# Will this change to a Trainium2 kernel pass its check?

The kernel runs 3 model parts in a row (bertl, olmo1, exaone) on the 8 cores of one Trainium2 chip. It is written with Tile and Bass and kept as a source tree under src/, which a build step joins into one file. The check builds it, runs it in the instruction-level simulator with the race detector on, and compares the outputs with a reference. The source before the change passes.

## The change

~~~diff
--- a/src/bertl/attn.py
+++ b/src/bertl/attn.py
@@ -5,10 +5,14 @@
 def scores(k, s, h):
     q, key, st = (k.sb[f"b.{n}.{s}"] for n in ("q", "k", "st"))
     part = slice(h * HD, (h + 1) * HD)
+    rows = [st[:, h * 3 + i, :] for i in range(3)]
     for i in range(3):
         ps = k.bank("sc", (T,))
         k.mm(ps[:], q[part, i * P : (i + 1) * P], key[part, :], True, True)
-        softmax.rows(k, k.sb[f"b.p{h}{i}.{s}"][:], ps[:], st[:, h * 3 + i, :])
+        softmax.top(k, ps[:], rows[i])
+        softmax.weigh(k, k.sb[f"b.p{h}{i}.{s}"][:], ps[:], rows[i])
+    for i in range(3):
+        softmax.divide(k, k.sb[f"b.p{h}{i}.{s}"][:], rows[i])
 def mix(k, s, h):
     v, out, pT = k.sb[f"b.v.{s}"], k.sb[f"b.mix.{s}"], k.sb[f"b.pT{h}.{s}"]
     part = slice(h * HD, (h + 1) * HD)
--- a/src/bertl/chain.py
+++ b/src/bertl/chain.py
@@ -5,15 +5,15 @@
     def step(name, run, cost, wait=0.0, **kw):
         return Step(f"b.{name}.{s}", lambda k: run(k, s), cost, wait, **kw)
     return [
-        step("flip", inp.flip, 2.8, 0.6),
-        step("q", qkv.q, 1.6, 0.6, needs=("vectors",)),
-        step("k", qkv.key, 1.6, 0.6),
+        step("flip", inp.flip, 3.2, 0.6),
+        step("q", qkv.q, 2.0, 0.6, needs=("vectors",)),
+        step("k", qkv.key, 1.9, 0.6),
         step("sc0", lambda k, s: attn.scores(k, s, 0), 0.6),
         step("v", qkv.v, 1.6, 0.3),
         step("sc1", lambda k, s: attn.scores(k, s, 1), 0.6, 0.7),
         step("own", inp.flip_own, 0.3),
-        step("mix0", lambda k, s: attn.mix(k, s, 0), 1.6, 0.6),
-        step("mix1", lambda k, s: attn.mix(k, s, 1), 1.6, 7.0),
+        step("mix0", lambda k, s: attn.mix(k, s, 0), 2.2, 0.6),
+        step("mix1", lambda k, s: attn.mix(k, s, 1), 2.2, 7.0),
         step("o", norm.project, 2.8, 0.8),
         step("ln1m", norm.ln1_mean, 0.4, 1.6),
         step("ln1v", norm.ln1_var, 0.4, 10.0),
@@ -24,5 +24,5 @@
         step("ln2v", norm.ln2_var, 0.4, 3.0),
     ]
 def tail(s):
-    return [Step(f"b.out.{s}", lambda k: out.out(k, s), 0.7, 0.0, needs=(f"b.ln2v.{s}", {"A": "o.g3.B", "B": "o.g4.B"}[s]))]
+    return [Step(f"b.out.{s}", lambda k: out.out(k, s), 0.7, 25.0, needs=(f"b.ln2v.{s}", "e.qkv"))]
 
--- a/src/bertl/inp.py
+++ b/src/bertl/inp.py
@@ -1,18 +1,16 @@
 import concourse.bass as bass
 from src.bertl.config import CORES, HEAD, KT, OWN, T, TAIL
 from src.common.types import BF, P
-ROWS = 2 * OWN
-def parts(k, s):
+TILES = T // P
+def load(k, s):
     x, t = k.ins["bertl_x"], k.sb[f"b.xtok.{s}"]
+    at = 0 if s == "A" else T
+    k.stream.load(f"b.xtok.{s}", (t[:], x[at : at + T, :].rearrange("(i p) d -> p i d", p=P)))
+def owned(s, xT, ps):
     if s == "B":
-        return [(t[:], x[T:, :].rearrange("(i p) d -> p i d", p=ROWS))]
-    head = x[: CORES * HEAD, :].rearrange("(i c t) d -> c t i d", c=2, t=HEAD)
-    tail = x[CORES * HEAD : T, :].rearrange("(i c t) d -> c t i d", c=2, t=TAIL)
-    out = []
-    for c in range(2):
-        out.append((t[c * OWN : c * OWN + HEAD], head[c]))
-        out.append((t[c * OWN + HEAD : (c + 1) * OWN], tail[c]))
-    return out
+        return [(xT, ps)]
+    slots, head = xT.rearrange("p (c t) -> p c t", c=CORES), CORES * HEAD
+    return [(slots[:, :, :HEAD], ps[:, :head].rearrange("p (c t) -> p c t", c=CORES)), (slots[:, :, HEAD:], ps[:, head:].rearrange("p (c t) -> p c t", c=CORES))]
 def own(k):
     x, pid = k.ins["bertl_x"], k.nc.gpsimd.partition_id()
     k.nc.gpsimd.dma_start(out=k.sb["b.xo.B"][:], in_=x[bass.ds(pid * OWN + T, OWN), :])
@@ -22,9 +20,11 @@
     t, xT = k.sb[f"b.xtok.{s}"], k.sb[f"b.xT.{s}"]
     for kt in range(KT):
         ps = k.bank("tr", (T,), BF)
-        for i in range(T // ROWS):
-            k.flip(ps[:, i * ROWS : (i + 1) * ROWS], t[:, i, kt::KT])
-        k.copy(xT[:, kt, :], ps[:])
+        for i in range(TILES):
+            k.flip(ps[:, i * P : (i + 1) * P], t[:, i, kt::KT])
+        k.turn ^= 1
+        for dst, src in owned(s, xT[:, kt, :], ps[:]):
+            k.copy(dst, src, "vs"[k.turn])
 def flip_own(k, s):
     ps = k.bank("tr", (KT, OWN), BF)
     for kt in range(KT):
--- a/src/bertl/load.py
+++ b/src/bertl/load.py
@@ -6,9 +6,9 @@
 def first(k, streams):
     w = k.sb["b.wqkv"]
     one, two = streams
-    k.stream.load(f"b.xtok.{one}", *inp.parts(k, one))
+    inp.load(k, one)
     k.stream.load("b.wqkv", *((w[:, i, :, :], k.ins[f"bertl_w_{n}"].rearrange("(p kt) n -> p kt n", p=P)) for i, n in enumerate("qkv")))
-    k.stream.load(f"b.xtok.{two}", *inp.parts(k, two))
+    inp.load(k, two)
 def second(k):
     for buf, name in (("b.wo", "w_o"), ("b.wup", "w_up"), ("b.wdn", "w_down")):
         k.stream.load(buf, (k.sb[buf][:], rows(k, name)))
--- a/src/bertl/plan.py
+++ b/src/bertl/plan.py
@@ -12,7 +12,7 @@
         def add(name, free, dtype, first, last, rows=P):
             at = lambda x: x if x == "start" or "." in x else f"b.{x}.{s}"
             out.append(Buf(f"b.{name}.{s}", free, dtype, at(first), at(last), rows))
-        add("xtok", (4, KT * P), BF, "start", "flip", 96)
+        add("xtok", (T // P, KT * P), BF, "start", "flip")
         add("xT", (KT, T), BF, "flip", "v")
         add("xo", (KT * P,), BF, "start", "own", OWN)
         add("xown", (KT, OWN), BF, "own", "o")
--- a/src/common/softmax.py
+++ b/src/common/softmax.py
@@ -1,12 +1,12 @@
 from src.common.types import ACT, ALU, AX
-def rows(k, out, ps, st, scale=None):
+def top(k, ps, st, scale=None):
     nc = k.nc
     nc.vector.tensor_reduce(out=st[:, 0:1], in_=ps, axis=AX.X, op=ALU.max, negate=True)
-    top = st[:, 0:1]
     if scale is not None:
-        nc.vector.tensor_scalar(out=st[:, 1:2], in0=top, scalar1=scale, scalar2=None, op0=ALU.mult)
-        top = st[:, 1:2]
-    k.act(out=out, in_=ps, func=ACT.Exp, bias=top, scale=1.0 if scale is None else scale, accum_out=st[:, 2:3])
-    nc.vector.reciprocal(out=st[:, 3:4], in_=st[:, 2:3])
-    nc.vector.tensor_scalar(out=out, in0=out, scalar1=st[:, 3:4], scalar2=None, op0=ALU.mult)
+        nc.vector.tensor_scalar(out=st[:, 0:1], in0=st[:, 0:1], scalar1=scale, scalar2=None, op0=ALU.mult)
+def weigh(k, out, ps, st, scale=None):
+    k.act(out=out, in_=ps, func=ACT.Exp, bias=st[:, 0:1], scale=1.0 if scale is None else scale, accum_out=st[:, 1:2])
+def divide(k, out, st):
+    k.nc.vector.reciprocal(out=st[:, 2:3], in_=st[:, 1:2])
+    k.nc.vector.tensor_scalar(out=out, in0=out, scalar1=st[:, 2:3], scalar2=None, op0=ALU.mult)
 
--- a/src/common/stream.py
+++ b/src/common/stream.py
@@ -4,12 +4,12 @@
     def __init__(self, k):
         self.k, self.turn, self.gate = k, 0, None
         self.sems = [k.tc.alloc_semaphore(f"stream{i}") for i in range(DEPTH)]
-    def load(self, name, *parts):
+    def load(self, name, *parts, queue=None):
         k, sem = self.k, self.sems[self.turn % DEPTH]
         self.turn += 1
         with k.tc.tile_critical(name=f"load_{name.replace('.', '_')}", done={(sem, 16 * len(parts)): [k.sb[name]]}) as section:
             for dst, src in parts:
-                k.nc.sync.dma_start(out=dst, in_=src).then_inc(sem, 16)
+                (queue or k.nc.sync).dma_start(out=dst, in_=src).then_inc(sem, 16)
         if self.gate is not None:
             order.after(k.tc, section, self.gate)
 
--- a/src/common/vectors.py
+++ b/src/common/vectors.py
@@ -13,7 +13,7 @@
         k.vectors[n] = (at, count)
         at += count
     assert at <= P
-    k.stream.load("c.rows", *parts)
+    k.stream.load("c.rows", *parts, queue=k.nc.scalar)
 def flip(k):
     ps = k.bank("tr", (P,), BF)
     k.flip(ps[:], k.sb["c.rows"][:])
--- a/src/olmo1/attn.py
+++ b/src/olmo1/attn.py
@@ -3,12 +3,17 @@
 from src.olmo1.config import FIRST, SCALE, TOKENS
 def scores(k, s, h):
     q, key, st = k.sb[f"o.q.{s}"], k.sb["o.k"], k.sb[f"o.st.{s}"]
+    done = []
     for i in range(TOKENS[s] // P):
         n = FIRST[s] + (i + 1) * P
-        ps = k.bank("sc", (4 * P,))
+        ps, row = k.bank("sc", (4 * P,)), st[:, h * 3 + i, :]
         k.mm(ps[:, :n], q[:, h, i * P : (i + 1) * P], key[:, h, :n], True, False)
         k.mm(ps[:, n - P : n], k.sb["c.ident"][:], k.sb["c.causal"][:], False, True)
-        softmax.rows(k, k.sb[f"o.p{h}{i}.{s}"][:, :n], ps[:, :n], st[:, h * 3 + i, :], SCALE)
+        softmax.top(k, ps[:, :n], row, SCALE)
+        done.append((k.sb[f"o.p{h}{i}.{s}"][:, :n], row))
+        softmax.weigh(k, done[-1][0], ps[:, :n], row, SCALE)
+    for p, row in done:
+        softmax.divide(k, p, row)
 def mix(k, s, h):
     v, pT, base, tiles = k.sb["o.v"], k.sb[f"o.pT{h}.{s}"], FIRST[s] // P, TOKENS[s] // P
     for i in range(tiles):
--- a/src/olmo1/chain.py
+++ b/src/olmo1/chain.py
@@ -28,7 +28,7 @@
     steps += [step(f"down{m}", at(mlp.down, m), "down", wait=(7.0, 9.0)[n] if m == KT - 1 else None) for m in range(KT)]
     return steps + [step("out", out.out)]
 def tail(s):
-    return [Step(f"o.tok.{s}", lambda k: out.tokens(k, s), COST["tok"]["AB".index(s)], needs=(f"o.out.{s}",))]
+    return [Step(f"o.tok.{s}", lambda k: out.tokens(k, s), COST["tok"]["AB".index(s)], 22.0, needs=(f"o.out.{s}", "e.qT"))]
 def tables():
     return [Step("o.tables", load.tables, 0.6, 1.4)]
 
--- a/src/order.py
+++ b/src/order.py
@@ -1,16 +1,16 @@
 ORDER = """
-b.flip.A vectors b.q.A b.flip.B b.k.A b.q.B b.sc0.A b.v.A b.sc1.A b.k.B b.own.A b.mix0.A b.sc0.B b.mix1.A b.v.B
-b.sc1.B b.own.B b.mix0.B b.mix1.B b.o.A b.ln1m.A b.ln1v.A b.o.B e.flip0 b.ln1m.B e.flip1 b.ln1v.B e.flip2 e.flip3
-b.up0.A b.up1.A b.up2.A b.up3.A o.tables b.down0.A b.up0.B b.up1.B b.up2.B b.up3.B b.down1.A b.down2.A b.down3.A
-b.down4.A b.down5.A b.down6.A b.down7.A b.down0.B b.down1.B b.down2.B b.down3.B b.down4.B b.down5.B b.down6.B
-b.down7.B e.flip4 e.flip5 b.fold.A e.flip6 b.ln2m.A e.flip7 b.ln2v.A b.fold.B o.hnm.A b.ln2m.B o.hnv.A b.ln2v.B
-o.hnm.B o.q0.A o.hnv.B o.k0.A o.q1.A o.k1.A o.v.A o.q0.B o.sc0.A o.k0.B o.sc1.A o.mix0.A o.q1.B o.mix1.A o.k1.B o.o.A
-o.v.B o.sc0.B o.sc1.B o.fold.A o.lnm.A o.mix0.B o.lnv.A o.mix1.B o.o.B o.g0.A o.u0.A o.g1.A o.u1.A o.g2.A o.u2.A
-o.g3.A o.u3.A o.g4.A o.fold.B o.u4.A o.g5.A o.lnm.B o.u5.A o.g6.A o.u6.A o.lnv.B o.g7.A o.u7.A o.down0.A o.down1.A
-o.down2.A o.down3.A o.down4.A o.down5.A o.down6.A o.down7.A o.down8.A o.down9.A o.down10.A o.down11.A o.down12.A
-o.down13.A o.down14.A o.down15.A o.gu.B o.out.A o.g2.B o.u2.B o.g3.B o.u3.B e.qkv o.g4.B o.u4.B e.qT o.g5.B e.sc
-o.u5.B o.g6.B o.u6.B o.g7.B e.pT o.u7.B o.down0.B e.mix o.down1.B o.down2.B o.down3.B o.down4.B o.down5.B e.o
-o.down6.B o.down7.B o.down8.B o.down9.B o.down10.B o.down11.B e.norm o.down12.B o.down13.B o.down14.B o.down15.B e.gu
-b.out.B b.out.A e.down o.tok.A o.out.B e.fold e.norm2 o.tok.B e.out
+b.flip.A b.flip.B vectors b.q.B b.q.A b.k.B b.k.A b.sc0.B b.v.B b.sc0.A b.sc1.B b.v.A b.own.B b.mix0.B b.sc1.A
+b.mix1.B b.own.A b.mix0.A b.mix1.A b.o.B b.ln1m.B b.ln1v.B b.o.A b.ln1m.A e.flip0 b.ln1v.A e.flip1 e.flip2 e.flip3
+b.up0.B b.up1.B b.up2.B b.up3.B b.up0.A b.up1.A b.down0.B b.down1.B b.down2.B b.down3.B b.down4.B b.down5.B b.down6.B
+b.down7.B b.up2.A b.up3.A e.flip4 b.down0.A b.down1.A b.down2.A b.down3.A b.down4.A b.down5.A b.down6.A b.down7.A
+b.fold.B e.flip5 o.tables b.ln2m.B e.flip6 b.ln2v.B e.flip7 o.hnm.B b.fold.A o.hnv.B b.ln2m.A b.ln2v.A o.hnm.A o.hnv.A
+o.q0.B o.k0.B o.q0.A o.k0.A o.q1.B o.q1.A o.k1.A o.k1.B o.v.A o.sc0.A o.sc1.A o.v.B o.mix0.A o.sc0.B o.mix1.A o.o.A
+o.sc1.B o.mix0.B o.fold.A o.lnm.A o.mix1.B o.lnv.A o.o.B o.g0.A o.u0.A o.g1.A o.u1.A o.g2.A o.u2.A o.g3.A o.fold.B
+o.u3.A o.g4.A o.lnm.B o.u4.A o.g5.A o.u5.A o.lnv.B o.g6.A o.u6.A o.g7.A o.u7.A o.down0.A o.down1.A o.down2.A o.down3.A
+o.down4.A o.down5.A o.down6.A o.down7.A o.down8.A o.down9.A o.down10.A o.gu.B o.g2.B o.u2.B o.down11.A o.down12.A
+o.down13.A o.down14.A o.down15.A o.g3.B o.u3.B o.g4.B o.out.A o.u4.B o.g5.B o.u5.B o.g6.B e.qkv o.u6.B o.g7.B e.qT
+o.u7.B o.down0.B o.down1.B e.sc o.down2.B o.down3.B o.down4.B e.pT o.down5.B o.down6.B o.down7.B o.down8.B o.down9.B
+o.down10.B o.down11.B o.down12.B o.down13.B e.mix o.down14.B o.down15.B b.out.A o.tok.A b.out.B e.o o.out.B e.norm
+o.tok.B e.gu e.down e.fold e.norm2 e.out
 """.split()
 
--- a/src/schedule.py
+++ b/src/schedule.py
@@ -8,21 +8,17 @@
 from src.olmo1 import chain as o, fold as o_fold, load as o_load, plan as o_plan
 from src.olmo1.config import KIN, VECTORS as O_VECTORS
 EVENTS = {
-    "b.k.A": (3, "o.fetch"),
+    "b.q.A": (3, "o.fetch", "e.kraw"),
     "b.o.B": (0, "e.tables"),
-    "b.o.A": (0, "e.kraw"),
-    "b.up0.A": (2,),
-    "b.down0.A": (2,),
-    "b.up0.B": (2,),
-    "b.down0.B": (1,),
-    "o.q0.A": (2,),
-    "o.g0.A": (2,),
-    "o.g4.A": (2,),
-    "o.o.B": (0, "e.wqkv"),
-    "o.g2.B": (0, "e.v"),
-    "o.g4.B": (0, "e.wo", "e.wg"),
+    "b.up0.B": (4,),
+    "b.fold.B": (2,),
+    "o.q0.B": (4,),
+    "o.q1.B": (3,),
+    "o.g4.A": (0, "e.wqkv"),
+    "e.qkv": (0, "e.v", "e.wo"),
+    "e.sc": (0, "e.wg"),
     "o.g6.B": (0, "e.wu"),
-    "o.down0.B": (0, "e.wd"),
+    "e.o": (0, "e.wd"),
 }
 DRIP = "b.up0.A"
 BERTL_WIRE = [f"{n}.{s}" for n in ("b.recvm", "b.hT", "b.recvd", "o.hn") for s in "AB"], {}, 8
@@ -76,7 +72,7 @@
         e_load.loads(k)[name[2:]]()
 def run(k, order):
     drip, start = drips(order), starts(order)
-    with k.tc.manual_schedule(engines={ENG.PE, ENG.Activation}):
+    with k.tc.manual_schedule(engines={ENG.PE, ENG.Activation, ENG.DVE}):
         for s in order:
             k.first = None
             s.run(k)
~~~

## Review

The change splits softmax into stages, moves the c.rows load to the scalar queue, rewrites the loads and the step order, and adds the DVE engine to the manual schedule. Which files does src/ hold, so that the places that set memory, semaphores and order can be found?

~~~text
$ wc -l src/*
    1 src/NAME
   24 src/bertl/attn.py
   27 src/bertl/chain.py
   12 src/bertl/config.py
   32 src/bertl/inp.py
   14 src/bertl/load.py
   15 src/bertl/mlp.py
   42 src/bertl/norm.py
   16 src/bertl/out.py
   40 src/bertl/plan.py
   18 src/bertl/qkv.py
  206 src/build.py
   73 src/common/arena.py
   23 src/common/consts.py
   30 src/common/exchange.py
   42 src/common/kit.py
   25 src/common/norms.py
   22 src/common/order.py
    2 src/common/reduce.py
   11 src/common/softmax.py
   14 src/common/stream.py
   17 src/common/types.py
   28 src/common/vectors.py
   48 src/exaone/attn.py
   10 src/exaone/cache.py
   21 src/exaone/chain.py
   14 src/exaone/config.py
   31 src/exaone/load.py
   17 src/exaone/mlp.py
   25 src/exaone/oproj.py
   19 src/exaone/out.py
   49 src/exaone/plan.py
   28 src/exaone/qkv.py
   18 src/main.py
   24 src/olmo1/attn.py
   33 src/olmo1/chain.py
   12 src/olmo1/config.py
   10 src/olmo1/fold.py
   32 src/olmo1/load.py
   34 src/olmo1/mlp.py
   37 src/olmo1/norm.py
   15 src/olmo1/oproj.py
   19 src/olmo1/out.py
   59 src/olmo1/plan.py
   25 src/olmo1/qkv.py
   15 src/order.py
   93 src/schedule.py
 1422 total
~~~

The listing gave 46 Python files and src/NAME, with src/schedule.py at 93 lines and src/common/arena.py at 73. The change rewrites EVENTS and the manual engines in src/schedule.py. How does that file turn ORDER and EVENTS into loads?

~~~text
$ cat -n src/schedule.py | sed -n '1,80p'
1	from src.bertl import chain as b, inp as b_inp, load as b_load, plan as b_plan
2	from src.common import consts, vectors
3	from src.common.order import Step, arrange
4	from src.common.types import ENG
5	from src.exaone import chain as e, load as e_load, plan as e_plan
6	from src.exaone.config import VECTORS as E_VECTORS
7	from src.order import ORDER
8	from src.olmo1 import chain as o, fold as o_fold, load as o_load, plan as o_plan
9	from src.olmo1.config import KIN, VECTORS as O_VECTORS
10	EVENTS = {
11	    "b.k.A": (3, "o.fetch"),
12	    "b.o.B": (0, "e.tables"),
13	    "b.o.A": (0, "e.kraw"),
14	    "b.up0.A": (2,),
15	    "b.down0.A": (2,),
16	    "b.up0.B": (2,),
17	    "b.down0.B": (1,),
18	    "o.q0.A": (2,),
19	    "o.g0.A": (2,),
20	    "o.g4.A": (2,),
21	    "o.o.B": (0, "e.wqkv"),
22	    "o.g2.B": (0, "e.v"),
23	    "o.g4.B": (0, "e.wo", "e.wg"),
24	    "o.g6.B": (0, "e.wu"),
25	    "o.down0.B": (0, "e.wd"),
26	}
27	DRIP = "b.up0.A"
28	BERTL_WIRE = [f"{n}.{s}" for n in ("b.recvm", "b.hT", "b.recvd", "o.hn") for s in "AB"], {}, 8
29	OLMO1_WIRE = (
30	    ["o.recv.A", "o.recv.B", "o.h2.A", "o.h2.B", "e.mixA", "e.yA"],
31	    dict(y0_A=(8, 48, 1024), y0_B=(8, 48, 1024), y1_A=(8, 16, 2048), y1_B=(8, 48, 2048)),
32	    21,
33	)
34	def begin(k, order):
35	    names = [f"bertl_{n}" for n in b_load.VECTORS] + [f"olmo1_{n}" for n in O_VECTORS] + [f"exaone_{n}" for n in E_VECTORS]
36	    k.at_olmo1 = k.folded = 0
37	    b_load.first(k, [s.name[-1] for s in order if s.name.startswith("b.flip")])
38	    consts.build(k)
39	    vectors.load(k, names)
40	    b_load.second(k)
41	    b_inp.own(k)
42	    k.wire.open(*BERTL_WIRE)
43	def chains():
44	    flips, tables = e.flips(), o.tables()
45	    flips[0].needs = ("b.o.A", "b.o.B")
46	    tables[0].needs = ("b.ln1v.A",)
47	    long = [b.chain("A") + o.chain("A") + e.chain(), b.chain("B") + o.chain("B")]
48	    long[0].insert(1, Step("vectors", vectors.flip, 0.2, 0.4))
49	    return long + [b.tail("A"), b.tail("B"), o.tail("A"), o.tail("B"), tables, flips]
50	def steps():
51	    order = arrange(chains(), ORDER)
52	    return [Step("start", lambda k: begin(k, order))] + order + [Step("end", lambda k: None)]
53	def drips(order):
54	    names = [s.name for s in order]
55	    return names[names.index(DRIP) :][: 3 * KIN]
56	def starts(order):
57	    out, left = {}, o_load.chunks()
58	    for s in order:
59	        n, *names = EVENTS.get(s.name, (0,))
60	        out |= dict.fromkeys([c[0] for c in left[:n]] + names, s.name)
61	        left = left[n:]
62	        if s.name in ("o.hnv.A", "o.hnv.B"):
63	            out["wire"] = s.name
64	    assert not left
65	    d = drips(order)
66	    return out | {"o.foldq": d[0], **{f"o.folded_{x}": d[i * KIN + KIN - 1] for i, x in enumerate("qkv")}, "o.foldedv": d[-1]}
67	def bufs(order):
68	    start = starts(order)
69	    return consts.bufs("start", "end") + vectors.bufs("start", "end") + b_plan.bufs() + o_plan.bufs(start) + e_plan.bufs(start)
70	def event(k, name):
71	    if name == "o.fetch":
72	        o_load.fetch_tables(k)
73	    elif name == "e.tables":
74	        e_load.tables(k)
75	    else:
76	        e_load.loads(k)[name[2:]]()
77	def run(k, order):
78	    drip, start = drips(order), starts(order)
79	    with k.tc.manual_schedule(engines={ENG.PE, ENG.Activation}):
80	        for s in order:
~~~

The file takes weight chunks by count from o_load.chunks(), requires none left, and spreads 3*KIN folding drips from b.up0.A on; the manual schedule covers PE and Activation. The lines also showed that starts(order) is handed to the olmo1 and exaone plans for their Buf lifetimes. How does the arena place these buffers, and what checks does it set?

~~~text
$ cat -n src/common/arena.py | sed -n '1,73p'
1	from dataclasses import dataclass
2	from src.common.types import BF, F32, P, SIZE, prod
3	LIMIT = 204 * 1024
4	BANK = 2048
5	BANKS = dict(
6	    sc=(0, 1),
7	    z=(2,),
8	    tr=(3, 4),
9	    mm=(5, 6),
10	    st=(7,),
11	    mlp=(0, 1, 5, 6),
12	    ex=(2, 3),
13	)
14	@dataclass
15	class Buf:
16	    name: str
17	    free: tuple
18	    dtype: object
19	    first: object
20	    last: object
21	    rows: int = P
22	    @property
23	    def bytes(self):
24	        return -(-prod(self.free) * SIZE[self.dtype] // 64) * 64
25	def both(step):
26	    return f"{step}.A", f"{step}.B"
27	def place(bufs, steps):
28	    when = {s: i for i, s in enumerate(steps)}
29	    at = lambda x: [when[s] for s in ((x,) if isinstance(x, str) else x)]
30	    span = {b.name: (min(at(b.first)), max(at(b.last))) for b in bufs}
31	    assert len(span) == len(bufs), "a name is used twice"
32	    assert all(lo <= hi for lo, hi in span.values()), [n for n, (lo, hi) in span.items() if lo > hi]
33	    length = lambda b: span[b.name][1] - span[b.name][0]
34	    orders = (
35	        lambda b: (span[b.name][0], -b.bytes),
36	        lambda b: (-b.bytes * length(b), span[b.name][0]),
37	        lambda b: (-b.bytes, span[b.name][0]),
38	        lambda b: (-length(b), span[b.name][0]),
39	    )
40	    return min((fill(sorted(bufs, key=o), span) for o in orders), key=lambda x: x[0] > LIMIT)
41	def fill(bufs, span):
42	    done, out, top = [], {}, 0
43	    for b in bufs:
44	        lo, hi = span[b.name]
45	        at = 0
46	        for start, end in sorted((out[o.name], out[o.name] + o.bytes) for o in done if span[o.name][0] <= hi and lo <= span[o.name][1]):
47	            if at + b.bytes <= start:
48	                break
49	            at = max(at, end)
50	        out[b.name] = at
51	        top = max(top, at + b.bytes)
52	        done.append(b)
53	    return top, out
54	class Arena:
55	    def __init__(self, pool, bufs, steps):
56	        self.pool, self.bufs = pool, {b.name: b for b in bufs}
57	        (top, self.at), self.tiles = place(bufs, steps), {}
58	        assert top <= LIMIT, f"the plan takes {top} bytes"
59	    def __getitem__(self, name):
60	        if name not in self.tiles:
61	            b = self.bufs[name]
62	            self.tiles[name] = self.pool.tile([b.rows, *b.free], b.dtype, name=name.replace(".", "_"), offset=self.at[name])
63	        return self.tiles[name]
64	class Banks:
65	    def __init__(self, pool):
66	        self.pool, self.turn, self.count = pool, dict.fromkeys(BANKS, 0), 0
67	    def get(self, use, free, dtype=F32, rows=P):
68	        assert prod(free) * SIZE[dtype] <= BANK
69	        ring = BANKS[use]
70	        bank = ring[self.turn[use] % len(ring)]
71	        self.turn[use] += 1
72	        self.count += 1
73	        return self.pool.tile([rows, *free], dtype, name=f"{use}{bank}_{self.count}", offset=bank * BANK)
~~~

Placement reuses bytes when step spans do not meet, and PSUM banks rotate in rings with sc and mlp sharing banks 0 and 1. Hazards so far: buffer spans under the new order, drips counted from b.up0.A, DVE order cycles. How many weight chunks does src/olmo1/load.py define, and which buffers do they write?

~~~text
$ cat -n src/olmo1/load.py | sed -n '1,32p'
1	from src.common.types import BF, P
2	from src.olmo1.config import DCHUNK, FT, GCHUNK, KT
3	def rows(k, name):
4	    return k.ins[f"olmo1_{name}"].rearrange("(kt p) n -> p kt n", p=P)
5	def chunks():
6	    out = [(f"o.w{n}", f"w_{n}", slice(0, 2 * P)) for n in "qkv"] + [("o.wo", "w_o", slice(0, KT * P))]
7	    for c in range(FT // GCHUNK):
8	        cut = slice(c * GCHUNK * P, (c + 1) * GCHUNK * P)
9	        out += [(f"o.wg{c}", "w_gate", cut), (f"o.wu{c}", "w_up", cut)]
10	    return out + [(f"o.wd{c}", "w_down", slice(c * DCHUNK * P, (c + 1) * DCHUNK * P)) for c in range(KT // DCHUNK)]
11	def load(k, n):
12	    for buf, name, cut in chunks()[k.at_olmo1 : k.at_olmo1 + n]:
13	        k.stream.load(buf, (k.sb[buf][:], rows(k, name)[:, :, cut]))
14	    k.at_olmo1 += n
15	def fetch_tables(k):
16	    t = k.sb["o.rtok"]
17	    for i, n in enumerate(("cos", "sin")):
18	        src = k.ins[f"olmo1_{n}"].rearrange("(i p) e -> p i e", p=P)
19	        k.nc.gpsimd.dma_start(out=t[:, :, i, :64], in_=src)
20	def tables(k):
21	    nc, t = k.nc, k.sb["o.rtok"]
22	    nc.vector.tensor_copy(out=t[:, :, :, 64:], in_=t[:, :, :, :64])
23	    for i, n in enumerate(("cos", "sin")):
24	        ps = k.bank("tr", (4, P), BF)
25	        for j in range(4):
26	            k.flip(ps[:, j, :], t[:, j, i, :])
27	        flat, out = ps[:].rearrange("p j t -> p (j t)"), k.sb[f"o.{n}"]
28	        if n == "cos":
29	            nc.vector.tensor_copy(out=out[:], in_=flat)
30	        else:
31	            nc.vector.tensor_copy(out=out[:64, :], in_=flat[:64, :])
32	            nc.vector.tensor_scalar_mul(out[64:, :], flat[64:, :], -1.0)
~~~

The arena was seen to trust the first and last steps named in each plan. Which first and last steps does src/olmo1/plan.py name for its weights, statistics and folded buffers?

~~~text
$ cat -n src/olmo1/plan.py | sed -n '1,59p'
1	from src.common.arena import Buf, both
2	from src.common.types import BF, CORES, F32, P
3	from src.olmo1.config import FT, KIN, KT, OWN, TOKENS
4	from src.olmo1.load import chunks
5	def weights(start):
6	    rows = dict(w_q=KT, w_k=KT, w_v=KT, w_o=2, w_gate=KT, w_up=KT, w_down=FT)
7	    out = []
8	    for buf, name, cut in chunks():
9	        if name in ("w_gate", "w_up"):
10	            m = cut.stop // P - 1
11	            end = (f"o.u{m}.A", f"o.u{m}.B" if m > 1 else "o.gu.B")
12	        else:
13	            end = start["o.folded_" + name[2]] if name in ("w_q", "w_k", "w_v") else both("o.o" if name == "w_o" else f"o.down{cut.stop // P - 1}")
14	        out.append(Buf(buf, (rows[name], cut.stop - cut.start), BF, start[buf], end))
15	    return out
16	def bufs(start):
17	    out = weights(start) + [
18	        Buf("o.wc", (KIN, 3, 2 * P), BF, start["o.foldq"], both("o.v")),
19	        Buf("o.ft", (2, 2 * P), F32, start["o.foldq"], start["o.foldedv"]),
20	        Buf("o.rtok", (4, 2, P), BF, start["o.fetch"], "o.tables"),
21	        Buf("o.cos", (4 * P,), BF, "o.tables", both("o.k1")),
22	        Buf("o.sin", (4 * P,), BF, "o.tables", both("o.k1")),
23	        Buf("o.k", (2, 4 * P), BF, both("o.q0"), both("o.sc1")),
24	        Buf("o.v", (4, 2 * P), BF, both("o.v"), both("o.mix1")),
25	    ]
26	    for s in "AB":
27	        n, own = TOKENS[s], OWN[s]
28	        gu = "g0" if s == "A" else "gu"
29	        def add(name, free, dtype, first, last, rows=P):
30	            out.append(Buf(f"o.{name}.{s}", free, dtype, f"o.{first}.{s}", f"o.{last}.{s}", rows))
31	        add("zin", (KIN, own), F32, "hnm", "hnv")
32	        add("hb", (KIN * own,), BF, "hnv", "q0")
33	        out.append(Buf(f"o.hn.{s}", (CORES, KIN * own), BF, "start", f"o.q0.{s}"))
34	        add("flat", (KIN, n), BF, "q0", "v")
35	        add("q", (2, n), BF, "q0", "sc1")
36	        add("rt", (2, n), F32, "q0", "k1")
37	        add("st", (6, 4), F32, "sc0", "sc1")
38	        for h in range(2):
39	            for i in range(n // P):
40	                add(f"p{h}{i}", (4 * P,), BF, f"sc{h}", f"mix{h}")
41	            add(f"pT{h}", (4, n), BF, f"mix{h}", f"mix{h}")
42	        add("mix", (2, n), BF, "mix0", "o")
43	        add("sendo", (CORES, KT * own), BF, "o", "fold")
44	        add("sendd", (CORES, KT * own), BF, "down0", "out")
45	        out.append(Buf(f"o.recv.{s}", (CORES, KT * own), BF, start["wire"], "e.fold" if s == "A" else "o.out.B"))
46	        add("z", (KT, own), F32, "fold", "out")
47	        add("c", (KT, own), F32, "lnm", "lnv")
48	        add("sq", (KT, own), BF, "hnm", "lnv")
49	        add("sums", (3, own), F32, "hnm", "lnv")
50	        add("h2b", (KT * own,), BF, "lnv", gu)
51	        out.append(Buf(f"o.h2.{s}", (CORES, KT * own), BF, start["wire"], "e.norm" if s == "A" else "o.u7.B"))
52	        if s == "A":
53	            add("h2k", (KT, n), BF, "g0", "u7")
54	        for i in range(2):
55	            add(f"t{i}", (n,), F32, gu, "u7")
56	        add("hid", (FT, n), BF, gu, f"down{KT - 1}")
57	        add("y", (KT, own), BF, "out", "tok")
58	        add("ytok", (KT * P,), BF, "tok", "tok", own)
59	    return out
~~~

The chunk list and the plan showed o.wq, o.wk and o.wv ending at fold drips, with o.recv and o.h2 opening at the wire step. Offsets and drip counts depend on constants not yet seen, among them KIN, FT, GCHUNK, DCHUNK and TOKENS. Which values do the config files of bertl and olmo1 set?

~~~text
$ grep -rnE '^[A-Z_, ]+ = |^(BF|F32|CORES)|config\.py' src
src/olmo1/chain.py:4:COST = dict(
src/olmo1/chain.py:8:WAIT = dict(
src/olmo1/norm.py:4:EPS = "c.eps6"
src/olmo1/config.py:1:KT = 16
src/olmo1/config.py:2:KIN = 8
src/olmo1/config.py:3:HEADS = 2
src/olmo1/config.py:4:FT = 8
src/olmo1/config.py:5:FIRST = dict(A=0, B=128)
src/olmo1/config.py:6:TOKENS = dict(A=128, B=384)
src/olmo1/config.py:7:OWN = dict(A=16, B=48)
src/olmo1/config.py:8:PIECE = dict(A=16, B=4)
src/olmo1/config.py:9:SCALE = 0.088388348
src/olmo1/config.py:10:GCHUNK, DCHUNK = 2, 4
src/olmo1/config.py:11:SHARDS = dict(w_q=(None, 8), w_k=(None, 8), w_v=(None, 8), w_o=(8, None), w_gate=(None, 8), w_up=(None, 8), w_down=(8, None))
src/olmo1/config.py:12:VECTORS = ["g_a", "g_m"]
src/main.py:8:ALL = ("core_a", "core_b", "hbm")
src/main.py:9:LAYERS = dict(bertl=BERTL, olmo1=OLMO1, exaone=EXAONE)
src/bertl/norm.py:5:EPS = "c.eps5"
src/bertl/config.py:1:CORES = 8
src/bertl/config.py:2:KT = 8
src/bertl/config.py:3:T = 384
src/bertl/config.py:4:OWN = 48
src/bertl/config.py:5:HEAD, TAIL = 32, 16
src/bertl/config.py:6:HEADS, HD = 2, 64
src/bertl/config.py:7:FT = 4
src/bertl/config.py:8:STREAMS = "AB"
src/bertl/config.py:9:SHARDS = dict(
src/bertl/load.py:3:VECTORS = ["b_q", "b_k", "b_v", "b_o", "g_a", "b_a", "b_up", "b_down", "g_m", "b_m"]
src/bertl/inp.py:4:ROWS = 2 * OWN
src/schedule.py:10:EVENTS = {
src/schedule.py:27:DRIP = "b.up0.A"
src/schedule.py:28:BERTL_WIRE = [f"{n}.{s}" for n in ("b.recvm", "b.hT", "b.recvd", "o.hn") for s in "AB"], {}, 8
src/common/kit.py:4:MAIN = "natural_log_exp_and_others"
src/common/kit.py:5:TABLES = {ACT.Exp: MAIN, ACT.Ln: MAIN, ACT.Gelu_apprx_tanh: "gelu_apprx_tanh_and_others", ACT.Silu: "silu_and_others"}
src/common/arena.py:3:LIMIT = 204 * 1024
src/common/arena.py:4:BANK = 2048
src/common/arena.py:5:BANKS = dict(
src/common/stream.py:2:DEPTH = 8
src/common/consts.py:4:EPS = {"c.eps5": 1e-5, "c.eps6": 1e-6}
src/common/types.py:2:BF = mybir.dt.bfloat16
(68 lines in all)
~~~

A hazard is the stream semaphores now being incremented from two queues, since c.rows moves to the scalar queue. DEPTH is 8, turns advance by issue, and the seventh load b.wdn may share its semaphore with a load that now comes at b.up0.B, ahead of b.down0.B. Which lines of docs/ speak of semaphore reuse, done counts and queue order?

~~~text
$ grep -rnE 'semaphore race|done=|tile_critical|same queue|in order on|manual_schedule' docs
(library or docs, not printed)
~~~

The grep in docs pointed to docs/trainium-docs/programming-models/02-tile.md lines 118 to 194 on sections, done values and manual schedules. What must hold when a later section increments a semaphore that an earlier section's readers still wait for?

~~~text
$ cat -n docs/trainium-docs/programming-models/02-tile.md | sed -n '138,204p'
(library or docs, not printed)
~~~

For a semaphore listed in done=, the page holds back an increment in a section until the count of the section before it is complete, increments from other cores excepted, and it counts values from a section's entry. The loads list their semaphores in done= and increment them from DMAs of their own core, which closes the reuse of stream semaphores, b.wdn included. The spans of the bertl buffers under the new order, with B now ahead of A in most bertl steps, are still open: which first and last steps does src/bertl/plan.py give?

~~~text
$ cat -n src/bertl/plan.py | sed -n '1,40p'
1	from src.bertl.config import FT, KT, OWN, T
2	from src.common.arena import Buf, both
3	from src.common.types import BF, CORES, F32, P
4	def bufs():
5	    out = [
6	        Buf("b.wqkv", (3, KT, P), BF, "start", both("b.v")),
7	        Buf("b.wo", (KT, KT * P), BF, "start", both("b.o")),
8	        Buf("b.wup", (KT, FT * P), BF, "start", both(f"b.up{FT - 1}")),
9	        Buf("b.wdn", (FT, KT * P), BF, "start", both(f"b.down{KT - 1}")),
10	    ]
11	    for s in "AB":
12	        def add(name, free, dtype, first, last, rows=P):
13	            at = lambda x: x if x == "start" or "." in x else f"b.{x}.{s}"
14	            out.append(Buf(f"b.{name}.{s}", free, dtype, at(first), at(last), rows))
15	        add("xtok", (4, KT * P), BF, "start", "flip", 96)
16	        add("xT", (KT, T), BF, "flip", "v")
17	        add("xo", (KT * P,), BF, "start", "own", OWN)
18	        add("xown", (KT, OWN), BF, "own", "o")
19	        add("q", (T,), BF, "q", "sc1")
20	        add("k", (T,), BF, "k", "sc1")
21	        add("v", (3, P), BF, "v", "mix1")
22	        for h in range(2):
23	            add(f"pT{h}", (3, T), BF, f"mix{h}", f"mix{h}")
24	            for i in range(3):
25	                add(f"p{h}{i}", (T,), BF, f"sc{h}", f"mix{h}")
26	        add("st", (6, 4), F32, "sc0", "sc1")
27	        add("mix", (T,), BF, "mix0", "o")
28	        add("recvm", (CORES, OWN), BF, "start", "o")
29	        add("sendd", (CORES, KT * OWN), BF, "down0", "fold")
30	        add("recvd", (CORES, KT * OWN), BF, "start", "fold")
31	        add("h", (KT, OWN), F32, "ln1v", "ln2m")
32	        add("c", (KT, OWN), F32, "ln1m", "ln2v")
33	        add("sq", (KT, OWN), BF, "ln1m", "ln2v")
34	        add("sums", (3, OWN), F32, "o", "ln2v")
35	        add("hb", (KT * OWN,), BF, "ln1v", f"up{FT - 1}")
36	        add("hT", (CORES, KT * OWN), BF, "start", f"up{FT - 1}")
37	        add("hid", (FT, T), BF, "up0", f"down{KT - 1}")
38	        out.append(Buf(f"b.y.{s}", (KT, OWN), BF, f"b.ln2v.{s}", (f"o.fold.{s}", f"b.out.{s}")))
39	        add("ytok", (KT * P,), BF, "out", "out", OWN)
40	    return out
~~~

The exaone buffers open at events that move, such as e.kraw at b.q.A and e.wd at e.o: which spans does src/exaone/plan.py give them?

~~~text
$ cat -n src/exaone/plan.py | sed -n '1,49p'
1	from src.common.arena import Buf
2	from src.common.types import BF, CORES, F32, P
3	from src.exaone.config import B, FT, G, HD, KT, PAIRS, PAST, ST
4	ROWS = B * G
5	def bufs(start):
6	    last = f"e.flip{PAIRS - 1}"
7	    return [
8	        Buf("e.wqkv", (KT, (G + 2) * HD), BF, start["e.wqkv"], "e.qkv"),
9	        Buf("e.kraw", (B, ST * HD), BF, start["e.kraw"], last),
10	        Buf("e.v", (B, ST * HD), BF, start["e.v"], "e.mix"),
11	        Buf("e.wo", (KT, 2 * P), BF, start["e.wo"], "e.o"),
12	        Buf("e.wg", (KT, FT * P), BF, start["e.wg"], "e.gu"),
13	        Buf("e.wu", (KT, FT * P), BF, start["e.wu"], "e.gu"),
14	        Buf("e.wd", (FT, KT * P), BF, start["e.wd"], "e.down"),
15	        Buf("e.gain", (G + 1, HD), F32, start["e.tables"], "e.qkv", B),
16	        Buf("e.gainh", (2, HD), BF, start["e.tables"], "e.qkv", B),
17	        Buf("e.turn", (2, HD // 2), BF, start["e.tables"], "e.qkv", B),
18	        Buf("e.bd", (PAIRS * 72,), BF, start["e.tables"], "e.sc"),
19	        Buf("e.ind", (B,), BF, start["e.tables"], "e.pT", ROWS),
20	        Buf("e.two0", (ST, P), BF, "e.flip0", last),
21	        Buf("e.two1", (ST, P), BF, "e.flip0", last),
22	        Buf("e.kT", (PAIRS, PAST), BF, "e.flip0", "e.sc"),
23	        Buf("e.qkv", (G + 1, HD), F32, "e.qkv", "e.qkv", B),
24	        Buf("e.t", (2, (G + 1) * HD), F32, "e.qkv", "e.qkv", B),
25	        Buf("e.ss", (2, G + 1), F32, "e.qkv", "e.qkv", B),
26	        Buf("e.qkb", (G + 1, HD), BF, "e.qkv", "e.qT", B),
27	        Buf("e.vnew", (HD,), BF, "e.qkv", "e.mix", B),
28	        Buf("e.knT", (PAIRS,), BF, "e.qT", "e.sc"),
29	        Buf("e.st", (16,), F32, "e.sc", "e.sc", ROWS),
30	        Buf("e.p", (PAST + 1,), BF, "e.sc", "e.pT", ROWS),
31	        Buf("e.pT", (ST, ROWS), BF, "e.pT", "e.mix"),
32	        Buf("e.en", (B,), BF, "e.pT", "e.pT", ROWS),
33	        Buf("e.pn", (ROWS,), BF, "e.pT", "e.mix", B),
34	        Buf("e.mixT", (2 * B,), BF, "e.mix", "e.o"),
35	        Buf("e.mixA", (CORES, 2 * B), BF, start["wire"], "e.o"),
36	        Buf("e.y", (2 * B,), F32, "e.o", "e.norm"),
37	        Buf("e.yA", (CORES, 2 * B), F32, start["wire"], "e.norm"),
38	        Buf("e.sq", (KT, B), F32, "e.norm", "e.norm2"),
39	        Buf("e.sqb", (KT, B), BF, "e.norm", "e.norm2"),
40	        Buf("e.root", (B,), F32, "e.norm", "e.norm2"),
41	        Buf("e.x1", (KT, B), F32, "e.norm", "e.norm2"),
42	        Buf("e.x1b", (KT, B), BF, "e.norm", "e.gu"),
43	        Buf("e.ga", (FT, B), F32, "e.gu", "e.gu"),
44	        Buf("e.hid", (FT, B), BF, "e.gu", "e.down"),
45	        Buf("e.d", (KT * B,), BF, "e.down", "e.fold"),
46	        Buf("e.z", (KT, B), F32, "e.fold", "e.norm2"),
47	        Buf("e.y2", (KT, B), BF, "e.norm2", "e.out"),
48	        Buf("e.tok", (KT * P,), BF, "e.out", "e.out", B),
49	    ]
~~~

The plans open four o.wd chunks by o.q1.B while o.wc still lives. Peak memory needs sizes: which shapes does the exaone config set?

~~~text
$ grep -rnE '^(B|G|HD|KT|FT|PAIRS|PAST|ST|NEW|[A-Z]+(, [A-Z]+)*) = |Buf\("c\.|Buf\(|VECTORS|wire\.(gather|scatter|send)' src/exaone
src/exaone/config.py:1:KT = 16
src/exaone/config.py:2:B = 16
src/exaone/config.py:3:G, HD = 4, 64
src/exaone/config.py:4:PAST = 1024
src/exaone/config.py:5:ST = 8
src/exaone/config.py:6:PAIRS = B // 2
src/exaone/config.py:7:FT = 4
src/exaone/config.py:8:EPS = "c.eps6"
src/exaone/config.py:9:SCALE = 0.125
src/exaone/config.py:10:SHARDS = dict(
src/exaone/config.py:14:VECTORS = ["g_a2", "g_m2"]
src/exaone/mlp.py:17:    k.wire.gather(k.sb["o.recv.A"][:], k.sb["e.d"][:])
src/exaone/attn.py:3:ROWS = B * G
src/exaone/attn.py:48:    k.wire.gather(k.sb["e.mixA"][:], k.sb["e.mixT"][:])
src/exaone/plan.py:4:ROWS = B * G
src/exaone/plan.py:8:        Buf("e.wqkv", (KT, (G + 2) * HD), BF, start["e.wqkv"], "e.qkv"),
src/exaone/plan.py:9:        Buf("e.kraw", (B, ST * HD), BF, start["e.kraw"], last),
src/exaone/plan.py:10:        Buf("e.v", (B, ST * HD), BF, start["e.v"], "e.mix"),
src/exaone/plan.py:11:        Buf("e.wo", (KT, 2 * P), BF, start["e.wo"], "e.o"),
src/exaone/plan.py:12:        Buf("e.wg", (KT, FT * P), BF, start["e.wg"], "e.gu"),
src/exaone/plan.py:13:        Buf("e.wu", (KT, FT * P), BF, start["e.wu"], "e.gu"),
src/exaone/plan.py:14:        Buf("e.wd", (FT, KT * P), BF, start["e.wd"], "e.down"),
src/exaone/plan.py:15:        Buf("e.gain", (G + 1, HD), F32, start["e.tables"], "e.qkv", B),
src/exaone/plan.py:16:        Buf("e.gainh", (2, HD), BF, start["e.tables"], "e.qkv", B),
src/exaone/plan.py:17:        Buf("e.turn", (2, HD // 2), BF, start["e.tables"], "e.qkv", B),
src/exaone/plan.py:18:        Buf("e.bd", (PAIRS * 72,), BF, start["e.tables"], "e.sc"),
src/exaone/plan.py:19:        Buf("e.ind", (B,), BF, start["e.tables"], "e.pT", ROWS),
src/exaone/plan.py:20:        Buf("e.two0", (ST, P), BF, "e.flip0", last),
src/exaone/plan.py:21:        Buf("e.two1", (ST, P), BF, "e.flip0", last),
src/exaone/plan.py:22:        Buf("e.kT", (PAIRS, PAST), BF, "e.flip0", "e.sc"),
src/exaone/plan.py:23:        Buf("e.qkv", (G + 1, HD), F32, "e.qkv", "e.qkv", B),
src/exaone/plan.py:24:        Buf("e.t", (2, (G + 1) * HD), F32, "e.qkv", "e.qkv", B),
src/exaone/plan.py:25:        Buf("e.ss", (2, G + 1), F32, "e.qkv", "e.qkv", B),
src/exaone/plan.py:26:        Buf("e.qkb", (G + 1, HD), BF, "e.qkv", "e.qT", B),
src/exaone/plan.py:27:        Buf("e.vnew", (HD,), BF, "e.qkv", "e.mix", B),
src/exaone/plan.py:28:        Buf("e.knT", (PAIRS,), BF, "e.qT", "e.sc"),
src/exaone/plan.py:29:        Buf("e.st", (16,), F32, "e.sc", "e.sc", ROWS),
src/exaone/plan.py:30:        Buf("e.p", (PAST + 1,), BF, "e.sc", "e.pT", ROWS),
src/exaone/plan.py:31:        Buf("e.pT", (ST, ROWS), BF, "e.pT", "e.mix"),
src/exaone/plan.py:32:        Buf("e.en", (B,), BF, "e.pT", "e.pT", ROWS),
(57 lines in all)
~~~

Constant and vector buffers live from start to end and count in every peak. Which Bufs do the files of src/common hold?

~~~text
$ grep -rnE 'Buf\(|nc\.(gpsimd|vector|scalar|sync)\.|k\.bank|SIZE|^P |P = ' src/common
src/common/kit.py:32:            self.nc.scalar.preload_act_table_set(self.table)
src/common/kit.py:33:        return self.nc.scalar.activation(out=out, in_=in_, func=func, **kw)
src/common/kit.py:39:            return self.nc.vector.tensor_copy(out=out, in_=in_)
src/common/kit.py:41:            return self.nc.gpsimd.tensor_copy(out=out, in_=in_)
src/common/kit.py:42:        return self.nc.scalar.copy(out=out, in_=in_)
src/common/arena.py:2:from src.common.types import BF, F32, P, SIZE, prod
src/common/arena.py:24:        return -(-prod(self.free) * SIZE[self.dtype] // 64) * 64
src/common/arena.py:68:        assert prod(free) * SIZE[dtype] <= BANK
src/common/stream.py:12:                k.nc.sync.dma_start(out=dst, in_=src).then_inc(sem, 16)
src/common/consts.py:7:        Buf("c.ident", (P,), BF, first, last),
src/common/consts.py:8:        *(Buf(f"c.avg{n}", (P,), F32, first, last) for n in (8, 16)),
src/common/consts.py:9:        *(Buf(f"c.avgh{n}", (P,), BF, first, last) for n in (8, 16)),
src/common/consts.py:10:        *(Buf(n, (1,), F32, first, last) for n in EPS),
src/common/consts.py:11:        Buf("c.causal", (P,), BF, first, last),
src/common/consts.py:18:            nc.vector.memset(k.sb[f"c.{n}{kts}"][:], 1.0 / (kts * P))
src/common/consts.py:20:        nc.vector.memset(k.sb[n][:], v)
src/common/consts.py:22:    nc.gpsimd.memset(m[:], 0.0)
src/common/consts.py:23:    nc.gpsimd.affine_select(out=m[:], in_=m[:], compare_op=ALU.is_ge, fill=-1e30, base=0, pattern=[[-1, P]], channel_multiplier=1)
src/common/vectors.py:4:    return [Buf("c.rows", (P,), BF, first, last), Buf("c.cols", (P,), F32, first, last)]
src/common/vectors.py:7:    k.nc.gpsimd.memset(rows[:], 0.0)
src/common/vectors.py:18:    ps = k.bank("tr", (P,), BF)
src/common/vectors.py:20:    k.nc.vector.tensor_copy(out=k.sb["c.cols"][:], in_=ps[:])
src/common/types.py:9:P = 128
src/common/types.py:11:GROUP = [list(range(CORES))]
src/common/types.py:12:SIZE = {BF: 2, F32: 4, I32: 4}
src/common/softmax.py:4:    nc.vector.tensor_reduce(out=st[:, 0:1], in_=ps, axis=AX.X, op=ALU.max, negate=True)
src/common/softmax.py:7:        nc.vector.tensor_scalar(out=st[:, 1:2], in0=top, scalar1=scale, scalar2=None, op0=ALU.mult)
src/common/softmax.py:10:    nc.vector.reciprocal(out=st[:, 3:4], in_=st[:, 2:3])
src/common/softmax.py:11:    nc.vector.tensor_scalar(out=out, in0=out, scalar1=st[:, 3:4], scalar2=None, op0=ALU.mult)
src/common/norms.py:13:    k.nc.vector.tensor_reduce(out=s[:, 0, :], in_=z.rearrange("p k t -> p t k"), axis=AX.X, op=ALU.add)
src/common/norms.py:16:    ps = k.bank("st", (t,))
src/common/norms.py:18:    k.nc.vector.tensor_copy(out=s[:, 1, :], in_=ps[:])
src/common/norms.py:19:    k.nc.vector.tensor_sub(c, z, spread(s[:, 1, :], kts))
src/common/norms.py:22:    ps = k.bank("st", (c.shape[2],))
src/common/norms.py:25:    k.nc.vector.tensor_mul(out, c, spread(s[:, 2, :], c.shape[1]))
~~~

Summing the printed plan sizes live at o.k1.A gives about 198 KB in decimal against LIMIT 208896, so the lower bound fits though packing is tight. No broken guard was found; the packing of memory near o.k1.A and the library's wire handshake stay unproved.

## Verdict

1. The change reorders steps and loads, splits softmax, loads c.rows from the scalar queue, and fixes DVE order.
2. Stream semaphores: DEPTH is 8, so a load at b.up0.B may reuse the semaphore of b.wdn's turn 6 before b.down0.B waits. By 02-tile.md line 157, an increment of a semaphore listed in done= is held back until the count of the section before it is complete (line 174 excepts increments from other cores; the loads make none). This also covers c.rows (turn 3). Closed.
3. Input layout: in stream A, for t below 32, old column (2i+c)*48+t held token (2i+c)*32+t, and columns (2i+c)*48+32 and up held the tail tokens from 256+(2i+c)*16 on; owned() writes the same slots. Stream B keeps token order. Closed.
4. Softmax: DVE runs the top calls, then the divide calls; with two sc banks a third score waits for the first Exp, written earlier. No cycle seen.
5. Chunks and drips: EVENTS hands out 3+4+2+4+3=16 chunks, as chunks() lists. The 24th drip is o.tables, before o.q0.B. Closed.
6. Wire: the wire step is now o.hnv.A; the library's handshake was not read. Unproved.
7. Memory weighs most: sizes live at o.k1.A sum to about 198080 bytes against LIMIT 208896. Four placement orders are tried; packing was not proved. Open, likely fits.
8. Outcome: likely passes.

Forecast: passes.

## The check

~~~text
tile_stack_bertl_olmo1_exaone.py: 45 modules, 1267 lines
Relative error of output 0 in the simulator: 3.108e-03
Relative error of output 1 in the simulator: 5.667e-03
Relative error of output 2 in the simulator: 8.544e-03
1 passed
~~~

## What the pass rests on

The run passed, with relative errors of 3.108e-03, 5.667e-03 and 8.544e-03, so the packing that had stayed open does fit LIMIT. The sum at o.k1.A, where e.wqkv is not yet open, lies 10816 bytes below that limit, the only margin counted. Does the build refuse the plan when e.wqkv opens at o.q1.B instead of o.g4.A?

EVENTS opens e.wqkv at o.g4.A, after o.wc, o.flat and o.rt have ended. The last olmo chunks open at o.q1.B, so at o.k1.A the plans sum to 198080 bytes: 13 chunks 106496, o.wc 12288, constants 2944, exaone 20800, o.recv and o.h2 32768, b.y 1536, o scratch 21248. Opening e.wqkv at o.q1.B adds 16*384*2=12288, giving 210368 above LIMIT 208896. No placement can fit, so Arena's assertion should stop the build.

~~~diff
--- a/src/schedule.py
+++ b/src/schedule.py
@@ -13,8 +13,7 @@
     "b.up0.B": (4,),
     "b.fold.B": (2,),
     "o.q0.B": (4,),
-    "o.q1.B": (3,),
-    "o.g4.A": (0, "e.wqkv"),
+    "o.q1.B": (3, "e.wqkv"),
     "e.qkv": (0, "e.v", "e.wo"),
     "e.sc": (0, "e.wg"),
     "o.g6.B": (0, "e.wu"),
~~~

Likely out of memory at the build: the assertion in src/common/arena.py line 58 should report that the plan takes at least 210368 bytes, and the simulator should never start.

~~~text
tile_stack_bertl_olmo1_exaone.py: 45 modules, 1266 lines
src/main.py:17: in tile_stack_bertl_olmo1_exaone_kernel
src/common/arena.py:58: in __init__
E   AssertionError: the plan takes 217472 bytes
1 failed
~~~

## Why

One condition of the pass is room in SBUF. src/schedule.py opens the last three o.wd chunks at o.q1.B but e.wqkv at o.g4.A, after both o.v steps, with which src/olmo1/plan.py ends o.wc. At o.k1.A the planned sizes sum to 198080 bytes, below LIMIT 208896 in src/common/arena.py. Opening e.wqkv at o.q1.B adds 12288, giving 210368; that run stopped at line 58 with "the plan takes 217472 bytes", the figure of a placement, above the sum. This bears out the memory condition alone; the runs do not isolate the stream semaphores, the DVE order or the wire. In these runs, the plan fitted with e.wqkv opened after both o.v steps, and failed with it opened at o.q1.B while o.wc and 13 olmo chunks were live.

Read before the verdict: src/schedule.py:1-80, src/common/arena.py:1-73, src/olmo1/load.py:1-32, src/olmo1/plan.py:1-59, docs/trainium-docs/programming-models/02-tile.md:138-204, src/bertl/plan.py:1-40, src/exaone/plan.py:1-49.
